# Will this change to a Trainium2 kernel pass its check?

The kernel runs 3 model parts in a row (vith, minicpm2, bitnet) on the 8 cores of one Trainium2 chip. It is written with Tile and Bass and kept as a source tree under src/, which a build step joins into one file. The check builds it, runs it in the instruction-level simulator with the race detector on, and compares the outputs with a reference. The source before the change passes.

## The change

~~~diff
--- a/src/bitnet/out_proj.py
+++ b/src/bitnet/out_proj.py
@@ -20,10 +20,10 @@
     sq = k.scratch((c.T, Q_OWN), F32, "row32", 3)
     nc.scalar.activation(sq[:], x1[:], ACT.Square, accum_out=k.buf("b_ssq")[:])
 def send(k):
-    begun = k.wire.begin(gather(box(k, "B1", CORES, Q_OWN)[: c.T], k.buf("b_x1h")[:], "R p n -> S p R n"))
+    begun = k.wire.begin(gather(box(k, "B0", CORES, Q_OWN)[: c.T], k.buf("b_x1h")[:], "R p n -> S p R n"))
     k.wire.finish(begun, sums(k, norms.turn(k, k.buf("b_ssq")[:])))
 def turn(k):
-    nc, rows, cols, step = k.nc, box(k, "B1", c.D)[: c.T, :], k.buf("b_h2T"), c.TILES // 4
+    nc, rows, cols, step = k.nc, box(k, "B0", c.D)[: c.T, :], k.buf("b_h2T"), c.TILES // 4
     for n, a in enumerate(range(0, c.TILES, step)):
         ps = k.bank("sc", (P, step, c.T), BF16)
         for i in range(step):
--- a/src/bitnet/plan.py
+++ b/src/bitnet/plan.py
@@ -21,7 +21,7 @@
     a.buf("b_vn", (PAST, PAIRS, c.HD), BF16, "m_qkvB", "b_attn")
     a.buf("b_wqkv", (P, c.TILES, Q_OWN + 2 * KV_OWN), BF16, "m_qkvA", "b_qkv")
     a.buf("b_wo", (P, c.TILES, Q_OWN), BF16, "m_ffnA", "b_out")
-    a.buf("b_wg", (P, c.TILES, FF_OWN), BF16, "m_ffnB2", "b_ffn")
+    a.buf("b_wg", (P, c.TILES, FF_OWN), BF16, "m_ffnA1", "b_ffn")
     a.buf("b_wu", (P, c.TILES, FF_OWN), BF16, "b_attn", "b_ffn")
     a.buf("b_wd", (c.FF_P, CORES, c.FF_TILES, Q_OWN), BF16, "b_out", "end")
     a.buf("b_rope", (P, P), BF16, "start", "b_attn")
--- a/src/common/consts.py
+++ b/src/common/consts.py
@@ -7,7 +7,6 @@
     arena.buf("ones", (P, P), BF16, first, last)
     arena.buf("ones32", (P, P), F32, first, last)
     arena.buf("power", (P, P), F32, first, last)
-    arena.buf("warm", (P, 512), BF16, first, last)
     arena.buf("causal", (P, P), BF16, first, last)
 def make(k):
     nc = k.nc
@@ -16,6 +15,5 @@
     nc.vector.memset(k.buf("ones")[:], 1.0)
     nc.vector.memset(k.buf("ones32")[:], 1.0)
     nc.vector.memset(k.buf("power")[:], -0.5)
-    nc.vector.memset(k.buf("warm")[:], 1.0)
     masks.make_causal_mask(nc, k.buf("causal")[:], NEVER)
 
--- a/src/common/matmul.py
+++ b/src/common/matmul.py
@@ -17,9 +17,10 @@
         if i % n == n - 1 or i == last:
             yield
 def keep_warm(k, n):
-    out = k.bank("mm", (128, 512)) if n else None
+    out = k.bank("mm", (128, 4, 128)) if n else None
     for _ in range(n):
-        k.nc.tensor.matmul(out, lhsT=k.buf("ident")[:], rhs=k.buf("warm")[:], start=True, stop=True)
+        ident = k.buf("ident")[:]
+        k.nc.tensor.matmul(out, lhsT=ident, rhs=ident.unsqueeze(1).broadcast_to([128, 4, 128]), start=True, stop=True)
 def fold(nc, out, ident, parts):
     accumulate(nc, out, [(ident, p) for p in parts])
 
--- a/src/minicpm2/ffn.py
+++ b/src/minicpm2/ffn.py
@@ -30,5 +30,5 @@
 def send(k, g):
     scatter_tiles(k, arrived(k, g), k.buf("m_part")[:])
 def arrived(k, g):
-    return box(k, "A1", CORES, c.TILES, g.mine)
+    return box(k, f"{g.name}1", CORES, c.TILES, g.mine)
 
--- a/src/minicpm2/out_proj.py
+++ b/src/minicpm2/out_proj.py
@@ -6,7 +6,7 @@
 from src.minicpm2.config import MIX_P, MIX_TILES
 def project(k, g, t):
     n = MIX_TILES
-    mix, mixT, w, part = (k.buf(x) for x in (f"m_mix{g.name}", f"m_mixT{t % 2}", "m_wo", "m_sum"))
+    mix, mixT, w, part = (k.buf(x) for x in (f"m_mix{g.name}", f"m_mixT{t % 2}", "m_wo", "m_part"))
     ps = k.bank("tr", (MIX_P, n, P), BF16)
     for i in range(n):
         k.nc.tensor.transpose(ps[:, i, :], mix[:, t - g.first, i * MIX_P : (i + 1) * MIX_P], k.buf("ident")[:])
--- a/src/minicpm2/plan.py
+++ b/src/minicpm2/plan.py
@@ -15,7 +15,7 @@
 ]
 OUT_LOADS = [Load("m_wo", "minicpm2_w_o", p=MIX_P)]
 DOWN_LOADS = [Load("m_wdown", "minicpm2_w_down", p=c.FF_P)]
-PHASES = {"A": ("v_ffnB", "m_qkvA", "m_qkvB", "m_ffnA", "m_ffnB"), "B": ("m_qkvA", "m_qkvB", "m_ffnA2", "b_attn", "b_out")}
+PHASES = {"A": ("v_ffnB", "m_qkvA", "m_qkvB", "m_ffnA", "m_ffnB"), "B": ("m_qkvA", "m_qkvB", "m_ffnA", "b_attn", "b_out")}
 def plan(a):
     a.buf("m_cs_rows", (P, 2, CHUNKS, TURNED), BF16, "start", "v_attn")
     a.buf("m_cs", (P, 2, 2, c.T), BF16, "start", "m_qkvB")
@@ -25,22 +25,21 @@
     a.buf("m_wo", (MIX_P, MIX_TILES, c.D), BF16, "v_qkv", "m_ffnA2")
     for i in range(2):
         a.buf(f"m_mixT{i}", (MIX_P, MIX_TILES, P), BF16, "m_qkvA", "m_ffnA2")
-    a.buf("m_sum", (P, CORES, c.TILES, GROUPS[0].mine), BF16, "m_qkvA", "m_ffnA2")
     a.buf("m_wgu", (P, 2, c.TILES, c.FF_TILES * c.FF_P), BF16, "v_out", "b_out")
     a.buf("m_wdown", (c.FF_P, c.FF_TILES, c.D), BF16, "v_ffnA", "b_out")
     a.buf("m_qA", (P, c.T), BF16, "m_qkvA", "m_qkvB")
     a.buf("m_qB", (c.HD, c.T), BF16, "m_qkvA", "m_qkvB")
     a.buf("m_kk", (P, c.T), BF16, "m_qkvA", "m_qkvB")
     a.buf("m_v", (P, CHUNKS, c.HD), BF16, "m_qkvA", "m_qkvB")
-    a.buf("m_part", (P, CORES, c.TILES, GROUPS[0].mine), BF16, "m_ffnA", "b_out")
+    a.buf("m_part", (P, CORES, c.TILES, GROUPS[0].mine), BF16, "m_qkvA", "b_out")
     for g in GROUPS:
         n, (arrive, attn, out, ffn, leave) = g.mine, PHASES[g.name]
-        a.buf(f"m_x{g.name}", (P, c.TILES, n), BF16, arrive, "b_qkv")
+        a.buf(f"m_x{g.name}", (P, c.TILES, n), BF16, arrive, "m_ffnA")
         a.buf(f"m_h{g.name}", (P, c.TILES, n), BF16, arrive, attn)
         a.buf(f"m_mix{g.name}", (P, g.chunks, c.COLS), BF16, attn, out)
         a.buf(f"m_x1{g.name}", (P, c.TILES, n), F32, out, leave)
         a.buf(f"m_h2{g.name}", (P, c.TILES, n), BF16, out, ffn)
-        down.plan(a, c, g, *{"A": ("m_ffnA", "m_ffnA"), "B": ("m_ffnB2", "b_out")}[g.name])
+        down.plan(a, c, g, *{"A": ("m_ffnA", "m_ffnA2"), "B": ("m_ffnA2", "b_out")}[g.name])
         a.buf(f"m_y{g.name}", (P, c.TILES, n), BF16, leave, "b_ffn")
         a.buf(f"m_rows{g.name}", (n, c.D + (1024 if g is GROUPS[0] else 0)), BF16, leave, "b_ffn")
 def load_hidden(k, stream):
--- a/src/schedule.py
+++ b/src/schedule.py
@@ -6,7 +6,7 @@
 from src.bitnet import plan as b_plan
 from src.bitnet import qkv as b_qkv
 from src.bitnet import rope as b_rope
-from src.common import consts, vectors
+from src.common import consts, down, vectors
 from src.common.exchange import Wire
 from src.common.groups import A, B
 from src.common.matmul import keep_warm
@@ -33,7 +33,7 @@
 from src.vith.config import C as V
 PHASES = [
     "start", "v_qkv", "v_attn", "v_out", "v_ffnA", "v_ffnB",
-    "m_qkvA", "m_qkvB", "m_ffnA", "m_ffnA2", "m_ffnB", "m_ffnB2", "b_qkv", "b_attn", "b_out", "b_ffn", "end",
+    "m_qkvA", "m_qkvB", "m_ffnA", "m_ffnA1", "m_ffnA2", "m_ffnB", "m_ffnB2", "b_qkv", "b_attn", "b_out", "b_ffn", "end",
 ]
 DRAM = {"y0": (V.T, V.D), "y1": (M.T, M.D)}
 SENDS = 25
@@ -78,8 +78,8 @@
 WINDOWS = [
     900, *[430] * 5, 400, 400,
     *[350] * 3, *[350] * 5,
-    *[300] * 4, *[265] * 9,
-    1400, 700, 900, 900, 1100, 1100, 0,
+    *[300] * 4, *[455] * 10,
+    700, 900, 900, 1000, 1000, 0,
 ]
 def load_later(k, stream):
     issue = lambda loads: lambda: stream.issue(loads)
@@ -116,42 +116,44 @@
     script = [(1, second, 1), (2, second, 0), *spread(stream.windows(5), 4, times=5), *spread(first, 5, times=4)]
     run(weave(m_attention.run(k, A), *spread(warm(k, 3), 2, times=3), *script))
 def minicpm2(k, stream):
-    run(m_out_proj.project(k, A, 1), m_qkv.heads(k, B))
-    norms, ffn = m_out_proj.normalize(k, A), m_ffn.run(k, A)
+    run(m_out_proj.project(k, A, 1))
+    rows = chain(*(v_handover.turn_rows(k, g) for g in (A, B)))
+    run(weave(m_qkv.heads(k, B), (2, rows, 2), (4, rows, 0)))
+    norms, second, ffn = m_out_proj.normalize(k, A), m_out_proj.normalize(k, B), m_ffn.run(k, A)
     m_out_proj.finish(k, A)
     run(limit(norms, 1))
-    run(weave(m_attention.run(k, B), (1, norms, 1), (2, norms, 0), *spread(stream.windows(4), 5, times=4)))
-    loads, scale = stream.windows(9), b_qkv.scale_weights(k)
-    run(weave(ffn, *spread(loads, 1, times=9), *spread(scale, 4, times=10, count=2)))
+    first = m_out_proj.project(k, B, B.first)
+    script = [(1, norms, 1), (2, norms, 0), *spread(stream.windows(4), 5, times=4), *spread(first, 5, times=4)]
+    run(weave(m_attention.run(k, B), *script))
+    run(m_out_proj.project(k, B, B.first + 1))
+    loads, scale = stream.windows(10), b_qkv.scale_weights(k)
+    send = chain(call(gpsimd_behind, k, down.hidden(k, M, A, 0)), call(v_handover.send_rows, k))
+    script = [(2, send, 0), (6, chain(call(m_out_proj.finish, k, B), limit(second, 1)), 0), (7, second, 1), (8, second, 0)]
+    store = chain(call(gpsimd_behind, k, down.hidden(k, M, A, 3)), call(v_handover.store, k))
+    script += [*spread(loads, 1, times=10), *spread(scale, 9, times=5, count=4), (10, store, 0)]
+    run(weave(ffn, *script))
     m_ffn.send(k, A)
-    run(*(m_out_proj.project(k, B, t) for t in B.range))
 def minicpm2_to_bitnet(k, stream):
-    run(weave(b_norm_in.run(k), (1, limit(k.keys, 3), 0)))
-    run(k.keys)
-    m_out_proj.finish(k, B)
-    norms = m_out_proj.normalize(k, B)
-    run(limit(norms, 2))
+    ffn = m_ffn.run(k, B)
+    run(limit(ffn, 4))
+    run(b_norm_in.run(k), k.keys, limit(ffn, 2))
     b_norm_in.in_order(k)
-    run(stream.windows(1))
     b_qkv.run(k)
     b_qkv.send(k)
-    run(norms, m_handover.turn_rows(k, A))
+    run(m_handover.turn_rows(k, A))
     b_norm_in.send_rows(k)
-    run(*(v_handover.turn_rows(k, g) for g in (A, B)))
-    v_handover.send_rows(k)
     m_handover.send_rows(k, A)
-    ffn = m_ffn.run(k, B)
-    run(limit(ffn, 1), stream.windows(1))
+    run(limit(ffn, 2), stream.windows(1))
     b_attention.turn_heads(k)
     run(weave(b_attention.attend(k), *spread(stream.windows(2), 1, times=2)))
     b_attention.send(k)
-    v_handover.store(k)
     m_handover.store(k, A)
-    run(weave(limit(ffn, 4), *spread(stream.windows(2), 1, times=2)))
+    run(weave(ffn, *spread(stream.windows(2), 1, times=2)))
+    m_ffn.send(k, B)
     b_out_proj.project(k)
     b_out_proj.send(k)
-    run(ffn)
-    m_ffn.send(k, B)
+    m_handover.finish(k, B)
+    run(m_handover.turn_rows(k, B))
 def bitnet(k, stream):
     b_out_proj.turn(k)
     run(stream.windows(1))
@@ -159,9 +161,8 @@
     for half in b_ffn.HALVES:
         b_ffn.up(k, half)
         b_ffn.send(k, half)
-    m_handover.finish(k, B)
-    run(m_handover.turn_rows(k, B))
     m_handover.send_rows(k, B)
+    keep_warm(k, 4)
     b_ffn.down(k)
     m_handover.store(k, B)
     b_ffn.output(k, k.outs[2])
--- a/src/vith/plan.py
+++ b/src/vith/plan.py
@@ -50,7 +50,7 @@
         a.buf(f"v_x1{g.name}", (P, c.TILES, n), F32, "v_out", after)
         a.buf(f"v_h2{g.name}", (P, c.TILES, n), BF16, "v_out", ffn)
         down.plan(a, c, g, ffn, ffn)
-        a.buf(f"v_rows{g.name}", (n, c.D), BF16, "m_ffnB", "b_attn")
+        a.buf(f"v_rows{g.name}", (n, c.D), BF16, "m_qkvB", "m_ffnA")
 def w_up(k):
     return k.buf("v_hidden")[:, 0, :].rearrange("p (k n) -> p k n", k=c.TILES)
 def w_down(k):
~~~

## Review

The diff rewrites the phase list, the windows and the minicpm2 and minicpm2_to_bitnet orders in src/schedule.py. Question: what does the old file hold around those hunks?

~~~text
$ cat -n src/schedule.py | sed -n '30,109p'
30	from src.vith import out_proj as v_out_proj
31	from src.vith import plan as v_plan
32	from src.vith import qkv as v_qkv
33	from src.vith.config import C as V
34	PHASES = [
35	    "start", "v_qkv", "v_attn", "v_out", "v_ffnA", "v_ffnB",
36	    "m_qkvA", "m_qkvB", "m_ffnA", "m_ffnA2", "m_ffnB", "m_ffnB2", "b_qkv", "b_attn", "b_out", "b_ffn", "end",
37	]
38	DRAM = {"y0": (V.T, V.D), "y1": (M.T, M.D)}
39	SENDS = 25
40	def program(k, stack):
41	    stream, k.pipeline = Stream(k), Pipeline(k)
42	    vith_start(k, stream)
43	    k.wire = Wire(k, stack, SENDS, DRAM)
44	    vith_middle(k, stream)
45	    vith_to_minicpm2(k, stream)
46	    minicpm2(k, stream)
47	    minicpm2_to_bitnet(k, stream)
48	    bitnet(k, stream)
49	def vith_start(k, stream):
50	    pid = k.nc.gpsimd.partition_id()
51	    v_norm_in.load(k)
52	    v_norm_in.load_gains(k)
53	    stream.issue(v_plan.QKV_LOADS)
54	    v_norm_in.load_bias(k)
55	    vectors.load(k)
56	    m_rope.load(k)
57	    b_rope.load(k)
58	    b_out_proj.load_gain(k)
59	    stream.issue(v_plan.LOADS)
60	    v_plan.load_hidden(k, stream)
61	    consts.make(k)
62	    v_norm_in.load_own_rows(k, pid)
63	    stats = [v_norm_in.statistics(k, t) for t in A.range]
64	    for t, (low, r) in zip(A.range, stats):
65	        v_norm_in.apply(k, t, low, r)
66	    stats = [v_norm_in.statistics(k, t) for t in B.range[:1]]
67	    keep_warm(k, 12)
68	    v_norm_in.prepare(k)
69	    run(v_norm_in.turn(k, A, 1))
70	    stats += [v_norm_in.statistics(k, t) for t in B.range[1:]]
71	    for t, (low, r) in zip(B.range, stats):
72	        v_norm_in.apply(k, t, low, r)
73	    vectors.turn(k)
74	    v_qkv.prepare(k)
75	    run(weave(v_qkv.run(k, A), *spread(v_norm_in.turn(k, B, 0), 3, count=3)))
76	    small = chain(*(call(v_norm_in.turn_own_rows, k, g) for g in (A, B)), m_rope.make(k), call(b_rope.make, k))
77	    run(weave(v_qkv.run(k, B), *spread(small, 2)))
78	WINDOWS = [
79	    900, *[430] * 5, 400, 400,
80	    *[350] * 3, *[350] * 5,
81	    *[300] * 4, *[265] * 9,
82	    1400, 700, 900, 900, 1100, 1100, 0,
83	]
84	def load_later(k, stream):
85	    issue = lambda loads: lambda: stream.issue(loads)
86	    hidden, values, down = (lambda f=f: f(k, stream) for f in (m_plan.load_hidden, b_cache.load_values, b_plan.load_down))
87	    first, b = (hidden, issue(m_plan.DOWN_LOADS)), b_plan.LOADS
88	    stream.later(WINDOWS, *first, issue(b[:3]), values, issue(b[3:4]), issue(b[4:5]), issue(b[5:]), down)
89	def warm(k, n):
90	    for _ in range(n):
91	        keep_warm(k, 1)
92	        yield
93	def vith_middle(k, stream):
94	    b_cache.load_keys(k, stream)
95	    stream.issue(m_plan.LOADS + m_plan.OUT_LOADS)
96	    load_later(k, stream)
97	    run(weave(v_attention.run(k), *spread(warm(k, 4), 1, times=4)))
98	    stream.window()
99	    run(v_ffn.fold_bias(k))
100	    run(v_out_proj.project(k, A))
101	    run(weave(v_out_proj.normalize(k, A), *spread(v_out_proj.project(k, B), 1)))
102	    k.keys = b_cache.turn_keys(k)
103	    fill = chain(limit(k.keys, 6), warm(k, 3))
104	    run(weave(v_out_proj.normalize(k, B), *spread(fill, 1, times=3, count=3)))
105	def vith_to_minicpm2(k, stream):
106	    scale = m_qkv.scale_weights(k)
107	    run(weave(v_ffn.run(k, A), *spread(stream.windows(5), 1, times=5), *spread(scale, 1, times=6, count=2)))
108	    first = chain(call(v_handover.finish, k, A), m_norm_in.run(k, A))
109	    script = [*spread(stream.windows(2), 4, times=2), (5, first, 2), (6, first, 1), (7, first, 0)]
~~~

The lines showed the phase names and the window list, but not how phases turn into addresses. src/schedule.py:78-88 ties windows to loads in stream order. Question: what is the old order in minicpm2, minicpm2_to_bitnet and bitnet, and which sends, projections and turns did the diff move?

~~~text
$ cat -n src/schedule.py | sed -n '108,170p'
108	    first = chain(call(v_handover.finish, k, A), m_norm_in.run(k, A))
109	    script = [*spread(stream.windows(2), 4, times=2), (5, first, 2), (6, first, 1), (7, first, 0)]
110	    run(weave(v_ffn.run(k, B), *script))
111	    run(weave(m_qkv.heads(k, A), *spread(stream.windows(3), 3, times=3)))
112	    v_handover.finish(k, B)
113	    second = m_norm_in.run(k, B)
114	    run(limit(second, 1))
115	    first = m_out_proj.project(k, A, 0)
116	    script = [(1, second, 1), (2, second, 0), *spread(stream.windows(5), 4, times=5), *spread(first, 5, times=4)]
117	    run(weave(m_attention.run(k, A), *spread(warm(k, 3), 2, times=3), *script))
118	def minicpm2(k, stream):
119	    run(m_out_proj.project(k, A, 1), m_qkv.heads(k, B))
120	    norms, ffn = m_out_proj.normalize(k, A), m_ffn.run(k, A)
121	    m_out_proj.finish(k, A)
122	    run(limit(norms, 1))
123	    run(weave(m_attention.run(k, B), (1, norms, 1), (2, norms, 0), *spread(stream.windows(4), 5, times=4)))
124	    loads, scale = stream.windows(9), b_qkv.scale_weights(k)
125	    run(weave(ffn, *spread(loads, 1, times=9), *spread(scale, 4, times=10, count=2)))
126	    m_ffn.send(k, A)
127	    run(*(m_out_proj.project(k, B, t) for t in B.range))
128	def minicpm2_to_bitnet(k, stream):
129	    run(weave(b_norm_in.run(k), (1, limit(k.keys, 3), 0)))
130	    run(k.keys)
131	    m_out_proj.finish(k, B)
132	    norms = m_out_proj.normalize(k, B)
133	    run(limit(norms, 2))
134	    b_norm_in.in_order(k)
135	    run(stream.windows(1))
136	    b_qkv.run(k)
137	    b_qkv.send(k)
138	    run(norms, m_handover.turn_rows(k, A))
139	    b_norm_in.send_rows(k)
140	    run(*(v_handover.turn_rows(k, g) for g in (A, B)))
141	    v_handover.send_rows(k)
142	    m_handover.send_rows(k, A)
143	    ffn = m_ffn.run(k, B)
144	    run(limit(ffn, 1), stream.windows(1))
145	    b_attention.turn_heads(k)
146	    run(weave(b_attention.attend(k), *spread(stream.windows(2), 1, times=2)))
147	    b_attention.send(k)
148	    v_handover.store(k)
149	    m_handover.store(k, A)
150	    run(weave(limit(ffn, 4), *spread(stream.windows(2), 1, times=2)))
151	    b_out_proj.project(k)
152	    b_out_proj.send(k)
153	    run(ffn)
154	    m_ffn.send(k, B)
155	def bitnet(k, stream):
156	    b_out_proj.turn(k)
157	    run(stream.windows(1))
158	    b_out_proj.inverse_rms(k)
159	    for half in b_ffn.HALVES:
160	        b_ffn.up(k, half)
161	        b_ffn.send(k, half)
162	    m_handover.finish(k, B)
163	    run(m_handover.turn_rows(k, B))
164	    m_handover.send_rows(k, B)
165	    b_ffn.down(k)
166	    m_handover.store(k, B)
167	    b_ffn.output(k, k.outs[2])
~~~

This look follows the down.plan call and the box and m_x names in the diff. Question: where are box, gpsimd_behind and hidden defined and used in src/?

~~~text
$ grep -rnE 'box\(|gpsimd_behind|down\.|def (hidden|plan|buf|scratch|bank|weave|spread|limit)\b|m_part|m_sum|m_x\{|m_rows|v_rows|"m_x|SENDS' src
src/minicpm2/handover.py:6:    acc = down.folded(k, ffn.arrived(k, g))
src/minicpm2/handover.py:7:    add_scaled(k, k.buf(f"m_y{g.name}")[:], acc, c.Y_SCALE, k.buf(f"m_x1{g.name}")[:])
src/minicpm2/handover.py:9:    yield from transpose.to_rows(k, k.buf(f"m_rows{g.name}"), k.buf(f"m_y{g.name}"))
src/minicpm2/handover.py:11:    output.send_rows(k, "y1", (g, k.buf(f"m_rows{g.name}")[:, : c.D]))
src/minicpm2/norm_in.py:7:    x = k.buf(f"m_x{g.name}")[:, :n, :]
src/minicpm2/norm_in.py:8:    begun = k.wire.begin(tiles(box(k, f"{g.name}0", CORES, n, g.mine), x))
src/minicpm2/plan.py:19:def plan(a):
src/minicpm2/plan.py:28:    a.buf("m_sum", (P, CORES, c.TILES, GROUPS[0].mine), BF16, "m_qkvA", "m_ffnA2")
src/minicpm2/plan.py:35:    a.buf("m_part", (P, CORES, c.TILES, GROUPS[0].mine), BF16, "m_ffnA", "b_out")
src/minicpm2/plan.py:38:        a.buf(f"m_x{g.name}", (P, c.TILES, n), BF16, arrive, "b_qkv")
src/minicpm2/plan.py:41:        a.buf(f"m_x1{g.name}", (P, c.TILES, n), F32, out, leave)
src/minicpm2/plan.py:43:        down.plan(a, c, g, *{"A": ("m_ffnA", "m_ffnA"), "B": ("m_ffnB2", "b_out")}[g.name])
src/minicpm2/plan.py:45:        a.buf(f"m_rows{g.name}", (n, c.D + (1024 if g is GROUPS[0] else 0)), BF16, leave, "b_ffn")
src/minicpm2/ffn.py:8:    nc, h, w = k.nc, box(k, f"{g.name}0", CORES, c.TILES, g.mine), k.buf("m_wgu")
src/minicpm2/ffn.py:25:        nc.vector.tensor_mul(down.hidden(k, c, g, f), s, rise)
src/minicpm2/ffn.py:29:    yield from down.project(k, c, g, k.buf("m_wdown"), k.buf("m_wdown"), k.buf("m_part"))
src/minicpm2/ffn.py:31:    scatter_tiles(k, arrived(k, g), k.buf("m_part")[:])
src/minicpm2/ffn.py:33:    return box(k, "A1", CORES, c.TILES, g.mine)
src/minicpm2/out_proj.py:9:    mix, mixT, w, part = (k.buf(x) for x in (f"m_mix{g.name}", f"m_mixT{t % 2}", "m_wo", "m_sum"))
src/minicpm2/out_proj.py:16:    yield from down.partial(k, "out", [mixT[:, i, :] for i in range(n)], w, (mixT, w, part), part[:, :, :, rows])
src/minicpm2/out_proj.py:18:        scatter_tiles(k, box(k, f"{g.name}1", CORES, c.TILES, g.mine), part[:])
src/minicpm2/out_proj.py:20:    acc = down.folded(k, box(k, f"{g.name}1", CORES, c.TILES, g.mine))
src/minicpm2/out_proj.py:21:    add_scaled(k, k.buf(f"m_x1{g.name}")[:], acc, c.Y_SCALE, k.buf(f"m_x{g.name}")[:])
src/minicpm2/out_proj.py:23:    x1, h2 = k.buf(f"m_x1{g.name}")[:], k.buf(f"m_h2{g.name}")[:]
src/minicpm2/out_proj.py:25:    begun = k.wire.begin(tiles(box(k, f"{g.name}0", CORES, c.TILES, g.mine), h2))
src/minicpm2/qkv.py:16:    return in_order(box(k, f"{g.name}0", CORES, n, g.mine), m % n, g)
src/schedule.py:13:from src.common.order import gpsimd_behind
src/schedule.py:39:SENDS = 25
src/schedule.py:43:    k.wire = Wire(k, stack, SENDS, DRAM)
src/common/down.py:3:def plan(arena, cfg, g, first, last):
src/common/down.py:6:def hidden(k, cfg, g, f):
src/common/arena.py:40:    def buf(self, name, shape, dtype, first, last, over=""):
src/common/order.py:1:def gpsimd_behind(k, value):
src/common/weave.py:11:def limit(steps, n):
src/common/weave.py:16:def weave(main, *script):
src/common/weave.py:28:def spread(steps, first, every=1, times=100, count=1):
src/common/consts.py:4:def plan(arena, first, last):
src/common/vectors.py:11:def plan(arena, first, last):
src/common/exchange.py:12:def plan(arena, first, last):
src/common/exchange.py:50:def box(k, name, *dims):
(76 lines in all)
~~~

The orders at src/schedule.py:118-167, the users of m_part and those of m_x in src/minicpm2 were shown; the arena's buf is defined at src/common/arena.py:40. Question: what does a phase range decide, and is its last phase inclusive?

~~~text
$ cat -n src/common/arena.py | sed -n '1,80p'
1	import random
2	from dataclasses import dataclass
3	from src.common.dims import P, size
4	LIMIT = 184 * 1024
5	GRAIN = 64
6	ORDERS = 600
7	@dataclass
8	class Buffer:
9	    name: str
10	    shape: tuple
11	    dtype: object
12	    first: int
13	    last: int
14	    over: str = ""
15	    offset: int = -1
16	    held: int = -1
17	    @property
18	    def bytes(self):
19	        n = size(self.dtype)
20	        for d in self.shape[1:]:
21	            n *= d
22	        return -(-n // GRAIN) * GRAIN
23	    def meets(self, other):
24	        return self.first <= max(other.last, other.held) and other.first <= max(self.last, self.held)
25	def fit(order):
26	    done, offsets = [], {}
27	    for b in order:
28	        at = 0
29	        for o in sorted((o for o in done if o.meets(b)), key=lambda o: offsets[o.name]):
30	            if offsets[o.name] - at >= b.bytes:
31	                break
32	            at = max(at, offsets[o.name] + o.bytes)
33	        offsets[b.name] = at
34	        done.append(b)
35	    return offsets
36	class Arena:
37	    def __init__(self, stages):
38	        self.at = {s: i for i, s in enumerate(stages)}
39	        self.buffers, self.tiles, self.pool = {}, {}, None
40	    def buf(self, name, shape, dtype, first, last, over=""):
41	        assert name not in self.buffers and shape[0] <= P, name
42	        b = self.buffers[name] = Buffer(name, tuple(shape), dtype, self.at[first], self.at[last], over)
43	        if over:
44	            base = self.buffers[over]
45	            assert max(base.last, base.held) < b.first and b.bytes <= base.bytes, name
46	            base.held = b.last
47	    def solve(self):
48	        rng, best = random.Random(1), None
49	        for n in range(ORDERS):
50	            noise = {b.name: 1 + (0.6 * rng.random() if n else 0) for b in self.buffers.values()}
51	            order = sorted((b for b in self.buffers.values() if not b.over), key=lambda b: (-b.bytes * noise[b.name], b.first, b.name))
52	            offsets = fit(order)
53	            peak = max(offsets[b.name] + b.bytes for b in order)
54	            if best is None or peak < best[0]:
55	                best = (peak, offsets)
56	            if peak <= LIMIT:
57	                break
58	        self.peak = best[0]
59	        assert self.peak <= LIMIT, f"SBUF plan needs {self.peak} bytes"
60	        for b in self.buffers.values():
61	            b.offset = best[1][b.over or b.name]
62	    def open(self, pool):
63	        self.pool = pool
64	    def tile(self, name):
65	        if name not in self.tiles:
66	            b = self.buffers[name]
67	            self.tiles[name] = self.pool.tile(list(b.shape), b.dtype, name=name, tag=name, offset=b.offset)
68	        return self.tiles[name]
~~~

This look follows box at src/common/exchange.py:50, which the diff re-keys to B0 and to the group's own slot 1. Question: how are boxes, the wire's semaphores and the DRAM copies set and waited on?

~~~text
$ cat -n src/common/exchange.py | sed -n '1,80p'
1	from dataclasses import dataclass
2	from src.common.dims import BF16, F32, P, WORLD
3	BOXES = {
4	    "A0": (P, 3072),
5	    "A1": (P, 3840),
6	    "B0": (P, 3072),
7	    "B1": (P, 3072),
8	    "X": (P, 320),
9	}
10	SCALES = {"A": 0, "B": 32}
11	FLOATS = {"scales": (64, 256), "sums": (8, 96)}
12	def plan(arena, first, last):
13	    for name, (p, cols) in BOXES.items():
14	        arena.buf(f"box_{name}", (p, cols), BF16, first, last)
15	    for name, shape in FLOATS.items():
16	        arena.buf(f"box_{name}", shape, F32, first, last)
17	@dataclass
18	class Move:
19	    out: object
20	    src: object
21	    how: dict
22	def gather(out, src, pattern):
23	    return Move(out, src, dict(repeat=pattern))
24	def scatter(out, src, pattern):
25	    return Move(out, src, dict(rearrange=pattern))
26	class Wire:
27	    def __init__(self, k, stack, sends, dram):
28	        self.dram = {name: k.nc.dram_tensor(name, list(shape), BF16) for name, shape in dram.items()}
29	        boxes = [k.buf(f"box_{name}")[:] for name in (*BOXES, *FLOATS)]
30	        whole = [t[tuple(slice(None) for _ in t.shape)] for t in self.dram.values()]
31	        self.cc = stack.enter_context(k.tc.collective(replica_groups=WORLD, shared_outs=[*boxes, *whole], sems=sends))
32	        self.sems = list(self.cc.sems)
33	    def take(self):
34	        return self.sems.pop(0)
35	    def begin(self, *moves):
36	        return self._add((self.take(), 0, []), moves)
37	    def finish(self, begun, *moves):
38	        sem, total, outs = self._add(begun, moves)
39	        self.cc.wait_inc(sem, total, acquire=outs)
40	    def send(self, *moves):
41	        self.finish(self.begin(*moves))
42	    def _add(self, begun, moves):
43	        sem, total, outs = begun
44	        for m in moves:
45	            total += self.cc.remote_dma_broadcast_einops(m.out, m.src, remote_sem=sem, **m.how)
46	        return sem, total, [*outs, *(m.out for m in moves)]
47	    @property
48	    def sent(self):
49	        return self.cc.last_trigger
50	def box(k, name, *dims):
51	    n, letters = 1, "abcd"[: len(dims)]
52	    for d in dims:
53	        n *= d
54	    v = k.buf(f"box_{name}")[:, :n]
55	    if len(dims) == 1:
56	        return v
57	    sizes = dict(zip(letters[:-1], dims))
58	    return v.rearrange(f"p ({' '.join(letters)}) -> p {' '.join(letters)}", **sizes)
59	def tiles(out, src):
60	    flat = src.rearrange("p m t -> p (m t)")
61	    return gather(out.rearrange("p r m t -> p r (m t)"), flat, "R p f -> S p R f")
62	def scale_row(k, group, n):
63	    at = SCALES[group]
64	    return k.buf("box_scales")[at : at + 1, : n * 8].rearrange("p (r m) -> p r m", m=n)
65	def scales(k, group, row):
66	    return gather(scale_row(k, group, row.shape[1]), row, "R p n -> S p R n")
67	def sums(k, row):
68	    return gather(k.buf("box_sums")[:], row, "R p n -> S (R p) n")
69	def scatter_tiles(k, out, src):
70	    flat = lambda t: t.rearrange("p r m t -> p r (m t)")
71	    k.wire.send(scatter(flat(out), flat(src), "R p S f -> S p R f"))
72	def scatter_mix(k, out, src):
73	    k.wire.send(scatter(out, src, "R (S j) t n -> S (t j) R n"))
~~~

Phases at src/common/arena.py:23-42 only place bytes, with both end phases inclusive; box memory at src/common/exchange.py:12-16 is static. Question: which box does each bitnet step write or read, and in which file, now that the diff moves bitnet from B1 to B0?

~~~text
$ grep -rnE 'box\(|wire\.|scatter_|in_order|gather\(|sent\b' src/bitnet
src/bitnet/norm_in.py:15:    begun = k.wire.begin(tiles(box(k, "A0", CORES, n, OWN), h))
src/bitnet/norm_in.py:21:    k.wire.finish(begun, scales(k, "A", norms.turn(k, r)))
src/bitnet/norm_in.py:25:    k.wire.send(scatter(box(k, "X", Q_OWN), rows, "R j (S n) -> S (R j) n"))
src/bitnet/norm_in.py:26:def in_order(k):
src/bitnet/norm_in.py:27:    src = box(k, "A0", CORES, n, OWN)[:, :SENDERS, :, :].rearrange("p r m j -> p m r j")
src/bitnet/attention.py:89:    k.wire.send(gather(box(k, "A0", CORES, COLS), flat, "R p f -> S p R f"))
src/bitnet/ffn.py:36:    moves, every = [], box(k, "A0", CORES, c.FF_TILES, c.T)
src/bitnet/ffn.py:40:        moves.append(gather(out, flat(k.buf("b_hid")[:n, f, :]), "R p f -> S p R f"))
src/bitnet/ffn.py:41:    k.wire.send(*moves)
src/bitnet/ffn.py:43:    hid, w, acc = box(k, "A0", CORES, c.FF_TILES, c.T), k.buf("b_wd"), k.bank("mm", (c.T, Q_OWN))
src/bitnet/ffn.py:48:    every = box(k, "B0", CORES, Q_OWN)[: c.T]
src/bitnet/out_proj.py:11:    src = box(k, "A0", CORES, c.HEADS, SEQ).rearrange("p r h b -> p h r b")
src/bitnet/out_proj.py:18:    nc.vector.tensor_add(x1[:], acc, box(k, "X", Q_OWN)[: c.T])
src/bitnet/out_proj.py:23:    begun = k.wire.begin(gather(box(k, "B1", CORES, Q_OWN)[: c.T], k.buf("b_x1h")[:], "R p n -> S p R n"))
src/bitnet/out_proj.py:24:    k.wire.finish(begun, sums(k, norms.turn(k, k.buf("b_ssq")[:])))
src/bitnet/out_proj.py:26:    nc, rows, cols, step = k.nc, box(k, "B1", c.D)[: c.T, :], k.buf("b_h2T"), c.TILES // 4
src/bitnet/qkv.py:18:    every = box(k, "A1", CORES * (Q_OWN + 2 * KV_OWN))[:SEQ, :]
src/bitnet/qkv.py:29:    k.wire.send(*moves)
~~~

The bitnet lines showed A0, A1, X and B0 users; the A0 and A1 names are unchanged, and B0 now serves both the MiniCPM FFN of group B and the output projection. Question: which step yields run in weave?

~~~text
$ grep -rnE '^.*$' src/common/weave.py
1:def run(*stages):
2:    for s in stages:
3:        for _ in s:
4:            pass
5:def chain(*stages):
6:    for s in stages:
7:        yield from s
8:def call(f, *args):
9:    f(*args)
10:    yield
11:def limit(steps, n):
12:    for _ in range(n):
13:        if next(steps, "end") == "end":
14:            return
15:        yield
16:def weave(main, *script):
17:    at = {}
18:    for n, steps, count in script:
19:        at.setdefault(n, []).append((steps, count))
20:    n = 0
21:    for n, _ in enumerate(main, 1):
22:        for steps, count in at.pop(n, ()):
23:            yield from limit(steps, count or 10**6)
24:        yield
25:    for n in sorted(at):
26:        for steps, count in at[n]:
27:            yield from limit(steps, count or 10**6)
28:def spread(steps, first, every=1, times=100, count=1):
29:    return [(first + i * every, steps, count) for i in range(times)]
~~~

This look follows down.plan, down.hidden and down.project from the diff and the list of uses. Question: what tiles does down.plan declare, and how many steps does down.project yield?

~~~text
$ cat -n src/common/down.py | sed -n '1,45p'
1	from src.common.dims import BANK_F32, BF16, CORES, P
2	from src.common.matmul import accumulate, accumulate_last, fold
3	def plan(arena, cfg, g, first, last):
4	    arena.buf(f"{cfg.name}_hid{g.name}", (cfg.FF_P, cfg.FF_TILES - 1, g.tokens), BF16, first, last)
5	    arena.buf(f"{cfg.name}_last{g.name}", (cfg.FF_P, g.tokens), BF16, first, last)
6	def hidden(k, cfg, g, f):
7	    last = f == cfg.FF_TILES - 1
8	    return k.buf(f"{cfg.name}_last{g.name}")[:] if last else k.buf(f"{cfg.name}_hid{g.name}")[:, f, :]
9	def partial(k, name, moving, w, buffers, part):
10	    nc, (rows, tokens), n = k.nc, moving[0].shape, part.shape[2]
11	    step = BANK_F32 // tokens
12	    for a in range(0, n, step):
13	        tiles = min(step, n - a)
14	        bank, acc = k.banks.whole("mm", (P, tiles, tokens))
15	        out = part[:, :, a : a + tiles, :].rearrange("p s m t -> p m s t")
16	        moved = acc.rearrange("p m (s t) -> p m s t", s=CORES)
17	        def fill():
18	            groups = []
19	            for m in range(tiles):
20	                cols = slice((a + m) * P, (a + m + 1) * P)
21	                groups.append((acc[:, m, :], [(w[:rows, i, cols], x) for i, x in enumerate(moving)]))
22	            if not a:
23	                return accumulate_last(nc, groups)
24	            return [accumulate(nc, *g) for g in groups][-1]
25	        def move(on_dve):
26	            return nc.vector.tensor_copy(out, moved) if on_dve else nc.scalar.copy(out, moved)
27	        k.pipeline.step(name, (bank, *buffers), fill, move)
28	        yield
29	def project(k, cfg, g, w, w_tile, part):
30	    moving = [hidden(k, cfg, g, f) for f in range(cfg.FF_TILES)]
31	    buffers = [k.buf(f"{cfg.name}_{n}{g.name}") for n in ("hid", "last")]
32	    yield from partial(k, "down", moving, w, (*buffers, w_tile, part), part[:])
33	def folded(k, recv):
34	    tiles, mine = recv.shape[2], recv.shape[3]
35	    acc = k.bank("ac", (P, tiles, mine))
36	    fold(k.nc, acc.rearrange("p m t -> p (m t)"), k.buf("ident")[:], [recv[:, r, :, :].rearrange("p m t -> p (m t)") for r in range(CORES)])
37	    return acc
~~~

This look follows m_ffn.run, whose generator the diff splits into limits of 4, 2 and 2 steps. Question: at which step are the reads of B0 finished, and what does the function compute between yields?

~~~text
$ cat -n src/minicpm2/ffn.py | sed -n '1,34p'
1	from src.common import down, norms
2	from src.common.dims import ACT, ALU, CORES, F32, P
3	from src.common.exchange import box, scatter_tiles
4	from src.common.groups import by_owner
5	from src.common.matmul import accumulate
6	from src.minicpm2.config import C as c
7	def up(k, g):
8	    nc, h, w = k.nc, box(k, f"{g.name}0", CORES, c.TILES, g.mine), k.buf("m_wgu")
9	    both = k.scratch((P, g.tokens), F32, "norm_both", 2)
10	    for f in range(c.FF_TILES):
11	        cols = slice(f * c.FF_P, (f + 1) * c.FF_P)
12	        gate, rise = (k.bank("mm", (c.FF_P, g.tokens)) for _ in range(2))
13	        accumulate(nc, gate, [(w[:, 0, m, cols], by_owner(h, m)) for m in range(c.TILES)])
14	        if f == 0:
15	            r = norms.rows_of(k, g)
16	            nc.vector.scalar_tensor_tensor(both[:], r, 0.5, r, ALU.mult, ALU.mult)
17	        pair = k.scratch((P, 2, g.tokens), F32, "row32", 3)
18	        t, s = pair[: c.FF_P, 0, :], pair[: c.FF_P, 1, :]
19	        nc.vector.tensor_mul(t, gate, r[: c.FF_P, :])
20	        nc.scalar.activation(t, t, ACT.Tanh, scale=0.5)
21	        nc.vector.tensor_mul(s, gate, both[: c.FF_P, :])
22	        nc.vector.scalar_tensor_tensor(s, t, 1.0, s, ALU.add, ALU.mult)
23	        yield
24	        accumulate(nc, rise, [(w[:, 1, m, cols], by_owner(h, m)) for m in range(c.TILES)])
25	        nc.vector.tensor_mul(down.hidden(k, c, g, f), s, rise)
26	        yield
27	def run(k, g):
28	    yield from up(k, g)
29	    yield from down.project(k, c, g, k.buf("m_wdown"), k.buf("m_wdown"), k.buf("m_part"))
30	def send(k, g):
31	    scatter_tiles(k, arrived(k, g), k.buf("m_part")[:])
32	def arrived(k, g):
33	    return box(k, "A1", CORES, c.TILES, g.mine)
~~~

The limits 4, 2 and 2 cover every read of B0 in up if FF_TILES is at most 4, since up yields twice per tile. The hidden tiles are read by down.project after the up steps. The diff moves b_wg earlier and changes the window bytes or times. Question: what are the load order and FF_TILES?

~~~text
$ grep -rnE 'Load\(|LOADS|FF_TILES *[=:]|FF_P *[=:]|FF_OWN *=|Q_OWN *=|KV_OWN *=|TILES *=|\bD *[=:]|def (later|window|windows|issue|load_down|load_values|load_hidden)|self\.(left|queue|budget|plan|pieces|sizes)|mine *=|MIX_P *=' src
src/minicpm2/config.py:2:C = Layer("minicpm2", T=512, D=1536, HEADS=3, HD=64, FF_P=120, FF_TILES=4, EPS=1e-6, SCALE=0.125, Y_SCALE=0.194)
src/minicpm2/config.py:5:IN_TILES = 10
src/minicpm2/config.py:6:MIX_P, MIX_TILES = 96, Q // 96
src/minicpm2/plan.py:11:LOADS = [
src/minicpm2/plan.py:12:    Load("m_wqkv", "minicpm2_w_q", cols=(0, Q)),
src/minicpm2/plan.py:13:    Load("m_wqkv", "minicpm2_w_k", cols=(Q, Q + K)),
src/minicpm2/plan.py:14:    Load("m_wqkv", "minicpm2_w_v", cols=(Q + K, Q + 2 * K)),
src/minicpm2/plan.py:16:OUT_LOADS = [Load("m_wo", "minicpm2_w_o", p=MIX_P)]
src/minicpm2/plan.py:17:DOWN_LOADS = [Load("m_wdown", "minicpm2_w_down", p=c.FF_P)]
src/minicpm2/plan.py:46:def load_hidden(k, stream):
src/schedule.py:53:    stream.issue(v_plan.QKV_LOADS)
src/schedule.py:59:    stream.issue(v_plan.LOADS)
src/schedule.py:87:    first, b = (hidden, issue(m_plan.DOWN_LOADS)), b_plan.LOADS
src/schedule.py:95:    stream.issue(m_plan.LOADS + m_plan.OUT_LOADS)
src/common/down.py:34:    tiles, mine = recv.shape[2], recv.shape[3]
src/common/layer.py:6:    D: int
src/common/layer.py:9:    FF_P: int
src/common/layer.py:10:    FF_TILES: int
src/common/stream.py:19:        self.todo, self.sizes, self.left = [], None, 0
src/common/stream.py:20:    def later(self, kbs, *loads):
src/common/stream.py:22:        self.todo, self.sizes, self.next = list(loads), [kb * 1024 for kb in kbs], 0
src/common/stream.py:23:        self.left = self.sizes[0]
src/common/stream.py:24:    def window(self, n=1):
src/common/stream.py:29:        while self.todo and self.next + (self.left <= 0) < self.open:
src/common/stream.py:31:    def windows(self, times):
src/common/stream.py:51:        if self.sizes is None:
src/common/stream.py:53:        while self.left <= 0 and self.next + 1 < len(self.sizes):
src/common/stream.py:55:            self.left += self.sizes[self.next]
src/common/stream.py:56:        self.left -= total(dst)
src/common/stream.py:58:    def issue(self, loads):
src/vith/config.py:2:C = Layer("vith", T=512, D=1280, HEADS=2, HD=80, FF_P=128, FF_TILES=5, EPS=1e-6, SCALE=0.111803399)
src/vith/plan.py:19:QKV_LOADS = [
src/vith/plan.py:20:    Load("v_wk", "vith_w_k", "(p k) n -> p k n"),
src/vith/plan.py:21:    Load("v_wq", "vith_w_q", "(p k) n -> p k n"),
src/vith/plan.py:22:    Load("v_wv", "vith_w_v", "(p k) n -> p k n"),
src/vith/plan.py:24:LOADS = [
src/vith/plan.py:25:    Load("v_wo", "vith_w_o", "(p k) n -> p k n"),
src/vith/plan.py:58:def load_hidden(k, stream):
src/build.py:121:            mine = bound(body) | {x.arg for x in args}
src/build.py:133:            mine = {x.id for g in n.generators for x in ast.walk(g.target) if isinstance(x, ast.Name)}
(54 lines in all)
~~~

FF_TILES is 4 in src/minicpm2/config.py:2, so up has 8 steps; D 1536 gives 12 tiles of 128 and, with 256 tokens likely per group, six down steps. The grep did not list bitnet's loads. Question: how does a window decide how far the loads at src/schedule.py:88 go, and when does a load open its tile?

~~~text
$ cat -n src/common/stream.py | sed -n '1,75p'
1	from dataclasses import dataclass
2	from src.common.dims import P, size
3	RING = 8
4	FULL = (RING, 512 * 1024)
5	WINDOW = (6, 160 * 1024)
6	@dataclass
7	class Load:
8	    buf: str
9	    src: str
10	    layout: str = "(k p) n -> p k n"
11	    p: int = P
12	    cols: tuple = ()
13	class Stream:
14	    def __init__(self, k):
15	        self.k, self.n, self.at = k, 0, 0
16	        self.depth, self.piece = FULL
17	        self.sems = [k.tc.alloc_semaphore(f"stream{i}") for i in range(RING)]
18	        self.gate, self.open = k.tc.alloc_semaphore("gate"), 0
19	        self.todo, self.sizes, self.left = [], None, 0
20	    def later(self, kbs, *loads):
21	        self.depth, self.piece = WINDOW
22	        self.todo, self.sizes, self.next = list(loads), [kb * 1024 for kb in kbs], 0
23	        self.left = self.sizes[0]
24	    def window(self, n=1):
25	        for _ in range(n):
26	            with self.k.tc.tile_critical(name=f"window{self.open}", done={}):
27	                self.k.nc.tensor.nop().then_inc(self.gate, 1)
28	            self.open += 1
29	        while self.todo and self.next + (self.left <= 0) < self.open:
30	            self.todo.pop(0)()
31	    def windows(self, times):
32	        for _ in range(times):
33	            self.window()
34	            yield
35	    def fill(self, tile, copies):
36	        pieces = [(self._window_of(d), d, s) for dst, src in copies for d, s in split(dst, src, self.piece)]
37	        sync, self.n, opened = self.k.nc.sync, self.n + 1, 0
38	        sems = [self.sems[(self.at + i) % self.depth] for i in range(min(self.depth, len(pieces)))]
39	        self.at += len(pieces)
40	        done = {(s, 16 * len(range(j, len(pieces), self.depth))): [tile[:]] for j, s in enumerate(sems)}
41	        with self.k.tc.tile_critical(name=f"load{self.n}", done=done):
42	            for i, (window, dst, src) in enumerate(pieces):
43	                sem, turn = sems[i % self.depth], i // self.depth
44	                if turn:
45	                    sync.wait_ge(sem, 16 * turn)
46	                if window > opened:
47	                    sync.wait_ge(self.gate, window)
48	                    opened = window
49	                sync.dma_start(out=dst, in_=src).then_inc(sem, 16)
50	    def _window_of(self, dst):
51	        if self.sizes is None:
52	            return 0
53	        while self.left <= 0 and self.next + 1 < len(self.sizes):
54	            self.next += 1
55	            self.left += self.sizes[self.next]
56	        self.left -= total(dst)
57	        return self.next + 1
58	    def issue(self, loads):
59	        for buf in dict.fromkeys(load.buf for load in loads):
60	            tile, copies = self.k.buf(buf), []
61	            for load in (x for x in loads if x.buf == buf):
62	                src = self.k.ins[load.src].rearrange(load.layout, p=load.p)
63	                a, b = load.cols or (0, src.shape[2])
64	                copies.append((tile[: load.p, :, a:b], src))
65	            self.fill(tile, copies)
66	def total(v):
67	    n = size(v.dtype)
68	    for d in v.shape:
69	        n *= d
70	    return n
71	def split(dst, src, most):
72	    k, n = dst.shape[1], -(-total(dst) // most)
73	    step = max(1, k // n)
74	    whole = [(dst[:, i : min(i + step, k)], src[:, i : min(i + step, k)]) for i in range(0, k, step)]
75	    parts = -(-n // k)
~~~

This look follows b_wg and its neighbours at src/bitnet/plan.py:21-27 in the diff, together with b_plan.LOADS at src/schedule.py:87-88. Question: which tensors stand ahead of b_wg in the stream?

~~~text
$ cat -n src/bitnet/plan.py | sed -n '1,58p'
1	from src.bitnet.config import C as c
2	from src.bitnet.config import FF_LAST, FF_OWN, IN_TILES, KV, KV_OWN, PAIRS, PAST, Q_OWN, SEQ
3	from src.common.dims import BF16, CORES, F32, OWN, P
4	from src.common.stream import Load
5	ALL = ("core_a", "core_b", "hbm")
6	SHARDS = {f"bitnet_{n}": (None, ALL) for n in ("w_q", "w_k", "w_v", "w_o", "w_gate", "w_up", "w_down")}
7	SHARDS |= {f"bitnet_{n}": (ALL, None, None, None) for n in ("k_past", "v_past")}
8	SHARDS["bitnet_g_m"] = (ALL,)
9	VECTORS = [("bitnet_g_a", c.TILES, P)]
10	LOADS = [
11	    Load("b_wqkv", "bitnet_w_q", cols=(0, Q_OWN)),
12	    Load("b_wqkv", "bitnet_w_k", cols=(Q_OWN, Q_OWN + KV_OWN)),
13	    Load("b_wqkv", "bitnet_w_v", cols=(Q_OWN + KV_OWN, Q_OWN + 2 * KV_OWN)),
14	    Load("b_wo", "bitnet_w_o"),
15	    Load("b_wg", "bitnet_w_gate", "(p k) n -> p k n"),
16	    Load("b_wu", "bitnet_w_up", "(p k) n -> p k n"),
17	]
18	def plan(a):
19	    a.buf("b_kn", (P, PAIRS // 4, 4, c.HD), BF16, "v_qkv", "m_ffnB")
20	    a.buf("b_kT", (P, PAIRS, PAST), BF16, "v_out", "b_attn")
21	    a.buf("b_vn", (PAST, PAIRS, c.HD), BF16, "m_qkvB", "b_attn")
22	    a.buf("b_wqkv", (P, c.TILES, Q_OWN + 2 * KV_OWN), BF16, "m_qkvA", "b_qkv")
23	    a.buf("b_wo", (P, c.TILES, Q_OWN), BF16, "m_ffnA", "b_out")
24	    a.buf("b_wg", (P, c.TILES, FF_OWN), BF16, "m_ffnB2", "b_ffn")
25	    a.buf("b_wu", (P, c.TILES, FF_OWN), BF16, "b_attn", "b_ffn")
26	    a.buf("b_wd", (c.FF_P, CORES, c.FF_TILES, Q_OWN), BF16, "b_out", "end")
27	    a.buf("b_rope", (P, P), BF16, "start", "b_attn")
28	    a.buf("b_gm", (c.T, Q_OWN), BF16, "start", "b_out")
29	    a.buf("b_rms", (P, c.T), F32, "b_out", "b_ffn")
30	    a.buf("b_rms_diag", (c.T, c.T), F32, "b_out", "b_ffn")
31	    a.buf("b_cs_row", (2, P), BF16, "start", "v_attn")
32	    a.buf("b_cs", (P, 2), F32, "start", "v_attn")
33	    a.buf("b_h", (P, IN_TILES, OWN), BF16, "m_ffnB", "b_qkv")
34	    a.buf("b_hT", (P, IN_TILES, c.T), BF16, "m_ffnB", "b_qkv")
35	    a.buf("b_qkv", (c.T, Q_OWN + 2 * KV_OWN), BF16, "m_ffnB", "b_attn")
36	    a.buf("b_cols", (P, c.HEADS + 2 * KV, SEQ), BF16, "b_attn", "b_attn")
37	    a.buf("b_turned", (P, c.HEADS + KV, SEQ), BF16, "b_attn", "b_attn")
38	    a.buf("b_mix", (P, c.HEADS, SEQ), BF16, "b_attn", "b_out")
39	    a.buf("b_mixT", (P, c.HEADS, c.T), BF16, "b_out", "b_out")
40	    a.buf("b_x1", (c.T, Q_OWN), F32, "b_out", "end")
41	    a.buf("b_x1h", (c.T, Q_OWN), BF16, "b_out", "b_ffn")
42	    a.buf("b_ssq", (c.T, 1), F32, "b_out", "b_ffn")
43	    a.buf("b_h2T", (P, c.TILES, c.T), BF16, "b_out", "b_ffn")
44	    a.buf("b_hid", (c.FF_P, c.FF_TILES, c.T), BF16, "b_ffn", "end")
45	    a.buf("b_y2", (c.T, Q_OWN), BF16, "end", "end")
46	def load_down(k, stream):
47	    tile, full = k.buf("b_wd"), c.FF_P * (c.FF_TILES - 1)
48	    rows = k.ins["bitnet_w_down"].rearrange("(r l) n -> r l n", r=CORES)
49	    copies = [(tile[:, :, f, :], rows[:, f * c.FF_P : (f + 1) * c.FF_P, :].rearrange("r p n -> p r n")) for f in range(c.FF_TILES - 1)]
50	    copies.append((tile[:FF_LAST, :, c.FF_TILES - 1, :], rows[:, full:, :].rearrange("r p n -> p r n")))
51	    stream.fill(tile, copies)
~~~

Stream lines 24-30 open a tile once its window is called, and src/bitnet/plan.py:10-17 puts b_wg after b_wqkv and b_wo. The exact step for b_wg and b_wd depends on PAIRS and FF_OWN, which were not printed, and attend's step count was not read. Question for the check: do the shortened ranges hold at run time?

## Verdict

1. The change moves group B's projection, norm and ViT output earlier, merges m_sum into m_part, shortens tile ranges, and re-keys boxes. 2. The function fit in src/common/arena.py can share bytes between ranges that do not meet. A hidden stays until m_ffnA2, so b_wg from m_ffnA1 cannot lie over it. 3. m_xB is read by finish at step 6; finish precedes the window in that step's script. b_wg follows b_wo in the stream and likely opens at window 26, also step 6, after that read. Sizes were partly inferred, so this stays open, weighed as likely safe. It is the heaviest risk. 4. b_wd, from b_out, could open in window 33 during attend, over tiles that end in b_attn. The steps of attend and the offsets were not read: open. 5. B0: FF_TILES is 4, so the limits 4, 2 and 2 cover all eight up steps, which read B0, before attend. Peers' attention data in A0 reaches b_out_proj.project before its send into B0, so PE order likely covers the old reads. 6. B1: peers send their B norm after reading B1, before the FFN send. 7. Tile's wait for the DMA read of m_part was not read: open. 8. The window list has 36 entries, and the window calls are also 36. The ViT store was not read; it likely reads DRAM y0. Outcome: likely passes.

Forecast: passes.

## The check

~~~text
tile_stack_vith_minicpm2_bitnet.py: 49 modules, 1761 lines
Relative error of output 0 in the simulator: 3.502e-03
Relative error of output 1 in the simulator: 3.964e-03
Relative error of output 2 in the simulator: 6.576e-03
1 passed
~~~

## What the pass rests on

The changed kernel passed; that does not say which choice carries it. The order at src/schedule.py in the diff puts m_ffn.send of B, then b_out_proj.send, then m_handover.finish of B, which reads the group's own slot B1. Question: does the kernel fail once the bitnet projection uses B1 again, in both send and turn?

The FFN partial sums of group B now arrive in box B1, and m_handover.finish for B folds them only after b_out_proj.send. The bitnet projection therefore moved to B0. With B1 in both send and turn, each peer's x1h broadcast lands in the first 2560 or so columns where FFN partials arrive and are still unread. A peer's broadcast is not ordered with another peer's scatter into the same core. The race detector should report a RaceCondition on box_B1; without it, output 1 would likely be wrong.

~~~diff
--- a/src/bitnet/out_proj.py
+++ b/src/bitnet/out_proj.py
@@ -20,10 +20,10 @@
     sq = k.scratch((c.T, Q_OWN), F32, "row32", 3)
     nc.scalar.activation(sq[:], x1[:], ACT.Square, accum_out=k.buf("b_ssq")[:])
 def send(k):
-    begun = k.wire.begin(gather(box(k, "B0", CORES, Q_OWN)[: c.T], k.buf("b_x1h")[:], "R p n -> S p R n"))
+    begun = k.wire.begin(gather(box(k, "B1", CORES, Q_OWN)[: c.T], k.buf("b_x1h")[:], "R p n -> S p R n"))
     k.wire.finish(begun, sums(k, norms.turn(k, k.buf("b_ssq")[:])))
 def turn(k):
-    nc, rows, cols, step = k.nc, box(k, "B0", c.D)[: c.T, :], k.buf("b_h2T"), c.TILES // 4
+    nc, rows, cols, step = k.nc, box(k, "B1", c.D)[: c.T, :], k.buf("b_h2T"), c.TILES // 4
     for n, a in enumerate(range(0, c.TILES, step)):
         ps = k.bank("sc", (P, step, c.T), BF16)
         for i in range(step):
~~~

The build likely succeeds and the run ends in a data race, a RaceCondition on box_B1 between a remote write of x1h and a remote write or read of the group B FFN partial sums.

~~~text
tile_stack_vith_minicpm2_bitnet.py: 49 modules, 1761 lines
E   concourse.bass_interp.WorkerRaceCondition: Worker process crashed during simulation: 1 (exit code 1), 2 (exit code 1), 3 (exit code 1), 4 (exit code 1), 5 (exit code 1), 6 (exit code 1), 7 (exit code 1), 8 (exit code 1)
E   Worker 1 raised bass_rust.RaceCondition: Multi-core race on box_B1_650: prior op issued by core 1, current op issued by core 2 (detected on core 0)
E   WRITE(box_B1_650) without proper synchronization with prior op WRITE(box_B1_650) that updates collective_19_88 to 6, but this WRITE only waited on collective_19_88 >= 0.
E   Prior Instruction I-4416 :  PL RemoteDMABroadcastHostgenTriggerAnt wait:S[collective_10_88]>=16 out=[dt.bfloat16@box_B1_650_set:[[3072, 128], [1, 3072]]] in=[dt.bfloat16@m_part_1983_set:[[3072, 128], [1, 3072]]] contiguous_bytes=768 remote_sem=142 remote_sem_name=collective_19_88 local_sem_update=SyncUpdate(sync_type='semaphore', id=166, ant_name='DMAHOSTGEN1_88', update_mode='sem-add-imm', update_value=16, update_reg=None) src_stride_d=768 src_stride_i=262144 src_stride_j=0 dst_stride_s=768 dst_stride_i=262144 dst_stride_j=0 dim_i=128 dim_j=1 dst_shared=False cce=0 cce_dtype=0 replica_group_size=8 port_peer_only=False  layer=timed_kernel
E   Current Instruction I-4449 :  PL RemoteDMABroadcastHostgenTriggerAnt wait:S[DVE_88]>=273 out=[dt.bfloat16@box_B1_650_set:[[3072, 96], [1, 2560]]] in=[dt.bfloat16@b_x1h_4444_set:[[320, 96], [1, 320]]] contiguous_bytes=640 remote_sem=143 remote_sem_name=collective_20_88 local_sem_update=SyncUpdate(sync_type='semaphore', id=167, ant_name='DMAHOSTGEN2_88', update_mode='sem-add-imm', update_value=16, update_reg=None) src_stride_d=0 src_stride_i=262144 src_stride_j=0 dst_stride_s=640 dst_stride_i=262144 dst_stride_j=0 dim_i=96 dim_j=1 dst_shared=False cce=0 cce_dtype=0 replica_group_size=8 port_peer_only=False  layer=timed_kernel
E   Prior WRITE AP: PhysicalAccessPattern(ap=[[3072, 128], [1, 384]], offset=384, dtype=dt.bfloat16, dynamic_ap_info=None, memref='box_B1_650', memsetref='box_B1_650_set', shape_register=None, bass_ap=None)
E   Current WRITE AP: PhysicalAccessPattern(ap=[[3072, 96], [1, 320]], offset=640, dtype=dt.bfloat16, dynamic_ap_info=None, memref='box_B1_650', memsetref='box_B1_650_set', shape_register=None, bass_ap=None)
E   Shadow view of prior WRITE:1368
E   Shadow view of current WRITE:2384
E   Prior Instruction Traceback:
E     File "test_sim_stack_vith_minicpm2_bitnet.py", line 1161, in test_tile_stack_vith_minicpm2_bitnet
E       _rtest()
E     File "test_sim_stack_vith_minicpm2_bitnet.py", line 867, in test_tile_stack_vith_minicpm2_bitnet
E       _ret = tile_stack_vith_minicpm2_bitnet_kernel(tc, ins, outs)
E     File "src/main.py:30, in tile_stack_vith_minicpm2_bitnet_kernel
E       schedule__program(common_kernel__Kernel(tc, ins, outs, arena, banks, small), stack)
E     File "src/schedule.py:47, in schedule__program
E       schedule__minicpm2_to_bitnet(k, stream)
E     File "src/schedule.py:152, in schedule__minicpm2_to_bitnet
E       minicpm2_ffn__send(k, common_groups__B)
E     File "src/minicpm2/ffn.py:31, in minicpm2_ffn__send
E       common_exchange__scatter_tiles(k, minicpm2_ffn__arrived(k, g), k.buf("m_part")[:])
E     File "src/common/exchange.py:71, in common_exchange__scatter_tiles
E       k.wire.send(common_exchange__scatter(flat(out), flat(src), "R p S f -> S p R f"))
E     File "src/common/exchange.py:41, in send
E       self.finish(self.begin(*moves))
E     File "src/common/exchange.py:36, in begin
E       return self._add((self.take(), 0, []), moves)
E     File "src/common/exchange.py:45, in _add
E       total += self.cc.remote_dma_broadcast_einops(m.out, m.src, remote_sem=sem, **m.how)
E     File "concourse/tile.py", line 989, in remote_dma_broadcast_einops
E     File "concourse/bass.py", line 830, in remote_dma_broadcast_einops
E   Current Instruction Traceback:
E     File "test_sim_stack_vith_minicpm2_bitnet.py", line 1161, in test_tile_stack_vith_minicpm2_bitnet
E       _rtest()
E     File "test_sim_stack_vith_minicpm2_bitnet.py", line 867, in test_tile_stack_vith_minicpm2_bitnet
E       _ret = tile_stack_vith_minicpm2_bitnet_kernel(tc, ins, outs)
E     File "src/main.py:30, in tile_stack_vith_minicpm2_bitnet_kernel
...
E       trigger = self.tc.nc.gpsimd.remote_dma_broadcast_einops(
E     File "concourse/bass.py", line 830, in remote_dma_broadcast_einops
E   (The other workers' errors are in this exception's `raised`, and on stderr.)
1 failed
~~~

## Why

In src/schedule.py the changed order runs m_ffn.send for B, b_out_proj.project, b_out_proj.send and then m_handover.finish for B, which folds the FFN partial sums. Those sums now arrive in box_B1, while src/bitnet/out_proj.py sends b_x1h into box_B0. With send and turn put back on B1, the run raised a RaceCondition, detected on core 0: core 1's write from m_part and core 2's write from b_x1h met in box_B1 without proper synchronization. That run isolates the box choice; the pass alone does not isolate the changed tile ranges, the reuse of m_part or the new stream windows. In these runs, the group B FFN send and the bitnet projection send held in different boxes, before and after the change, and failed in the same one.

Read before the verdict: src/schedule.py:30-109, src/schedule.py:108-170, src/common/arena.py:1-80, src/common/exchange.py:1-80, src/common/down.py:1-45, src/minicpm2/ffn.py:1-34, src/common/stream.py:1-75, src/bitnet/plan.py:1-58.
